# Will this change to a Trainium2 kernel pass its check?

The kernel runs 4 model parts in a row (moonenc, mixerb, ret350, qwenmoe) on the 8 cores of one Trainium2 chip. It is written with Tile and Bass and kept as a source tree under src/, which a build step joins into one file. The check builds it, runs it in the instruction-level simulator with the race detector on, and compares the outputs with a reference. The source before the change passes.

## The change

~~~diff
--- /dev/null
+++ b/src/moonenc/first.py
@@ -0,0 +1,78 @@
+from concourse import bass
+from src.common.mm import accumulate
+from src.common.norms import STATS, inv_sqrt
+from src.common.order import preload, warm
+from src.common.types import ACT, ALU, BF16, F32
+from src.moonenc.config import EPS, GOT, HEAD, KP, KT, TILES, TURNED, WIDTH
+from src.moonenc.qkv import rotate
+FLIP_BANKS, OUT_BANKS, WARM_BANK = (1, 2), (3, 4, 5), 6
+PARTS = (("k", 1), ("q", 0), ("v", 2))
+def load(ctx):
+    act, sp, ins = ctx.nc.scalar, ctx.nc.sync, ctx.ins
+    x, src = ctx.keep("f.x", [128, TILES, WIDTH], BF16), ins["moonenc_x"].rearrange("(k p) c -> p k c", p=128)
+    for j in range(TILES):
+        act.dma_start(out=x[:, j, :], in_=src[:, j, :])
+    w, core = ctx.keep("f.raw", [KP, KT, 3, HEAD], BF16), ctx.core(sp)
+    for name, z in PARTS:
+        sp.dma_start(out=w[:, :, z, :], in_=ins[f"moonenc_w_{name}"][0].rearrange("(k p) n -> p k n", p=KP)[:, :, bass.ds(core * HEAD, HEAD)])
+    gain = ctx.keep("f.gain", [KP, KT], BF16)
+    act.dma_start(out=gain[:], in_=ins["moonenc_g_a"][0].rearrange("(k p) -> p k", p=KP))
+    raw = ctx.keep("f.angles", [128, 2, TILES, TURNED // 2], BF16)
+    for j, key in enumerate(("moonenc_cos", "moonenc_sin")):
+        act.dma_start(out=raw[:, j], in_=ins[key].rearrange("(k p) n -> p k n", p=128))
+def tables(ctx):
+    pool, raw = ctx.nc.gpsimd, ctx.held("f.angles")
+    turn = ctx.keep("f.turn", [128, TILES, 2, TURNED // 2, 2], BF16)
+    for k in range(2):
+        pool.tensor_copy(turn[:, :, 0, :, k], raw[:, 0])
+        pool.tensor_scalar(turn[:, :, 1, :, k], raw[:, 1], -1.0 if k == 0 else 1.0, None, ALU.mult)
+def weights(ctx):
+    gain, raw = ctx.tile("f.gain32", [KP, KT], F32), ctx.held("f.raw")
+    ctx.nc.scalar.activation(gain[:], ctx.held("f.gain")[:], ACT.Copy)
+    w = ctx.keep("f.w", [KP, KT, 3, HEAD], BF16)
+    for k in range(KT):
+        ctx.nc.scalar.activation(w[:, k], raw[:, k], ACT.Copy, scale=gain[:, k : k + 1])
+class Tile:
+    def __init__(self, ctx, j):
+        self.ctx, self.nc, self.j, self.x = ctx, ctx.nc, j, ctx.held("f.x")[:, j, :]
+    def stats(self):
+        v, st = self.nc.vector, self.ctx.tile(f"f.stats{self.j}", [128, STATS + 3], F32)
+        v.bn_stats(st[:, :STATS], self.x)
+        v.bn_aggr(st[:, STATS : STATS + 2], st[:, :STATS])
+        self.mean, self.rstd = st[:, STATS : STATS + 1], st[:, STATS + 2 : STATS + 3]
+        inv_sqrt(self.ctx, self.rstd, st[:, STATS + 1 : STATS + 2], EPS)
+    def center(self):
+        v = self.nc.vector
+        self.h, self.diag = self.ctx.tile(f"f.h{self.j % 2}", [128, WIDTH], BF16), self.ctx.tile(f"f.diag{self.j % 2}", [128, 128], BF16)
+        v.tensor_scalar(self.h[:], self.x, self.mean, None, ALU.subtract)
+        v.tensor_scalar(self.diag[:], self.ctx.held("ident")[:], self.rstd, None, ALU.mult)
+    def flip(self):
+        ps = self.ctx.mem.bank("f.flip", FLIP_BANKS[self.j % 2], [KP, KT, 128], F32)
+        for k in range(KT):
+            accumulate(self.nc, ps[:, k, :], [(self.h[:, KP * k : KP * (k + 1)], self.diag[:])])
+        self.hT = self.ctx.tile(f"f.hT{self.j % 2}", [KP, KT, 128], BF16)
+        self.nc.scalar.activation(self.hT[:], ps[:], ACT.Copy)
+    def products(self):
+        w, got = self.ctx.held("f.w"), self.ctx.held("m.got")
+        ps = self.ctx.mem.bank("f.out", OUT_BANKS[self.j % 3], [128, GOT - 1], F32)
+        accumulate(self.nc, ps[:], [(self.hT[:, k, :], w[:, k].rearrange("p z d -> p (z d)")) for k in range(KT)])
+        out = got[:, self.j, : GOT - 1]
+        self.nc.scalar.activation(out, ps[:], ACT.Copy)
+        both = out[:, : 2 * HEAD].rearrange("p (z d) -> p z d", z=2)
+        rotate(self.ctx, both[:, :, :TURNED], self.ctx.held("f.turn")[:, self.j], f"f.t{self.j % 2}")
+def run(ctx):
+    tiles = [Tile(ctx, j) for j in range(TILES)]
+    preload(ctx, ACT.Exp)
+    weights(ctx)
+    tiles[0].stats()
+    tables(ctx)
+    for j in range(TILES + 1):
+        if j + 1 < TILES:
+            tiles[j + 1].stats()
+        if j < TILES:
+            tiles[j].center()
+            tiles[j].flip()
+        if j:
+            tiles[j - 1].products()
+        warm(ctx, WARM_BANK, 0.4)
+
--- a/src/moonenc/plan.py
+++ b/src/moonenc/plan.py
@@ -1,6 +1,7 @@
 from src.common.stream import rows
 from src.common.types import BF16
 from src.moonenc.config import GOT, HEADS, HEAD, HIDDEN, HT, KP, KT, LAYERS, OWN, TILES, TURNED, WIDTH
+GAINS = ((0, "m"), (1, "a"), (1, "m"))
 STAGES = ["start"] + [f"moonenc.{i}.{s}" for i in range(LAYERS) for s in ("qkv", "attend", "project", "mlp")] + ["moonenc.end"]
 def buffers():
     first, last = "start", "moonenc.end"
@@ -16,8 +17,8 @@
         "m.hT.up": KT * OWN * 2,
         "m.send": HEADS * 3 * HEAD * 2,
         "m.got": TILES * GOT * 2,
-        "m.t1": HEADS * TURNED * 2,
-        "m.t2": HEADS * TURNED * 2,
+        "m.t.1": HEADS * TURNED * 2,
+        "m.t.2": HEADS * TURNED * 2,
         "m.qT": TILES * 256,
         "m.kT": TILES * 256,
         "m.mixN": TILES * HEAD * 2,
@@ -26,13 +27,26 @@
     }
     for k in range(2):
         sizes |= {f"m.negmax{k}": 64, f"m.diag{k}": 256, f"m.prob{k}": TILES * 256, f"m.rec{k}": 64}
-    sizes |= {f"m.gain.{norm}{i}": WIDTH * 2 for norm in "am" for i in range(LAYERS)}
-    return {name: (size, first, last) for name, size in sizes.items()}
+    sizes |= {f"m.gain.{norm}{i}": WIDTH * 2 for i, norm in GAINS}
+    out = {name: (size, first, last) for name, size in sizes.items()}
+    at_start = {
+        "f.x": TILES * WIDTH * 2,
+        "f.raw": KT * 3 * HEAD * 2,
+        "f.w": KT * 3 * HEAD * 2,
+        "f.gain": 64,
+        "f.gain32": 64,
+        "f.angles": TILES * TURNED * 2,
+        "f.turn": TILES * 2 * TURNED * 2,
+    }
+    at_start |= {f"f.stats{j}": 64 for j in range(TILES)}
+    for k in range(2):
+        at_start |= {f"f.h{k}": WIDTH * 2, f"f.diag{k}": 256, f"f.hT{k}": KT * 256, f"f.t{k}.1": 2 * TURNED * 2, f"f.t{k}.2": 2 * TURNED * 2}
+    return out | {name: (size, first, first) for name, size in at_start.items()}
 def loads(i):
     out, stage = [], f"moonenc.{i}."
     def pick(ap):
         return ap[i]
-    for w in ("k", "q", "v"):
+    for w in ("k", "q", "v") if i else ():
         out += rows(stage + w, f"moonenc_w_{w}", KP, KT, WIDTH, stage + "qkv", BF16, pick)
     out += rows(stage + "o", "moonenc_w_o", KP, KT, WIDTH, stage + "project", BF16, pick)
     out += rows(stage + "up", "moonenc_w_up", KP, KT, HIDDEN, stage + "mlp", BF16, pick, lambda ins: ins["moonenc_b_up"][i : i + 1, :])
--- a/src/moonenc/qkv.py
+++ b/src/moonenc/qkv.py
@@ -18,11 +18,11 @@
         accumulate(nc, out[:], [(hT[:, k, :], w[f"moonenc.{i}.{name}"][:, k, :]) for k in range(KT)])
         made = nc.scalar.activation(send[:, :, z, :], out[:].rearrange("p (h e) -> p h e", e=HEAD), ACT.Copy)
         if z < 2:
-            rotate(ctx, send[:, :, z, :TURNED])
+            rotate(ctx, send[:, :, z, :TURNED], ctx.held("m.turn")[:], "m.t")
     ctx.net.scatter("got", send[:].rearrange("p h z e -> p h (z e)"), "R (k i) S d -> S (i R) k d", made, k=TILES)
-def rotate(ctx, x):
-    v, turn, shape = ctx.nc.vector, ctx.held("m.turn"), [OWN, HEADS, TURNED]
-    t1, t2 = ctx.tile("m.t1", shape, BF16), ctx.tile("m.t2", shape, BF16)
+def rotate(ctx, x, turn, tag):
+    v, shape = ctx.nc.vector, list(x.shape)
+    t1, t2 = ctx.tile(f"{tag}.1", shape, BF16), ctx.tile(f"{tag}.2", shape, BF16)
     cos, sin = (turn[:, j].rearrange("p n two -> p (n two)")[:, None, :].to_broadcast(shape) for j in range(2))
     pairs = lambda ap: ap.rearrange("p h (n two) -> p h n two", two=2)
     v.tensor_tensor(t1[:], x, cos, ALU.mult)
--- a/src/moonenc/start.py
+++ b/src/moonenc/start.py
@@ -1,44 +1,40 @@
-from src.common.order import warm
 from src.common.rows import own
-from src.common.types import ACT, ALU, BF16, F32
+from src.common.types import ACT, BF16, F32
 from src.moonenc.config import GOT, HEAD, KP, KT, LAYERS, OWN, TILES, TURNED, WIDTH
-X_BANK, WARM_BANK = 0, 7
-def load(ctx):
-    act, ins = ctx.nc.scalar, ctx.ins
+from src.moonenc.plan import GAINS
+X_BANK = 0
+def load_later(ctx):
+    core, ins = ctx.core(ctx.nc.sync), ctx.ins
     x = ctx.keep("m.x", [OWN, WIDTH], BF16)
-    act.dma_start(out=x[:], in_=own(ins["moonenc_x"], ctx.core(act)))
-    tile, src = gain(ctx, 0, "a")
-    act.dma_start(out=tile[:], in_=src)
+    out = [(x, x[:], own(ins["moonenc_x"], core))]
     raw = ctx.keep("m.turn.raw", [OWN, 2, TURNED // 2], BF16)
     for j, key in enumerate(("moonenc_cos", "moonenc_sin")):
-        act.dma_start(out=raw[:, j, :], in_=own(ins[key], ctx.core(act)))
+        out.append((raw, raw[:, j, :], own(ins[key], core)))
+    for i, norm in GAINS:
+        tile = ctx.keep(f"m.gain.{norm}{i}", [OWN, WIDTH], BF16)
+        out.append((tile, tile[:], ins[f"moonenc_g_{norm}"][i : i + 1, :].partition_broadcast(OWN)[:, 0, :]))
+    line = ctx.keep("m.line", [1, LAYERS, WIDTH], BF16)
+    return out + [(line, line[:], ins["moonenc_b_down"][None])]
+def open_round(ctx, i):
+    got = {"got": ctx.held("m.got")[:, :, : GOT - 1]} if i else {}
+    ctx.net.open(**got, mix=ctx.held("m.mix")[:].rearrange("p (r d) -> p r d", d=HEAD))
+def prepare(ctx):
+    nc = ctx.nc
+    for name in ("m.qT", "m.kT"):
+        nc.gpsimd.memset(ctx.keep(name, [128, TILES * 128], BF16)[:], 0.0)
+    nc.gpsimd.memset(ctx.keep("m.got", [128, TILES, GOT], BF16)[:, :, GOT - 1 :], 1.0)
     ctx.kept["m.hT.up"] = hT = ctx.tile("m.hT.up", [KP + 1, KT, OWN], BF16)
-    act.dma_start(out=hT[KP : KP + 1, 0, :], in_=ctx.held("ones")[:1, :OWN])
-def gain(ctx, i, norm):
-    return ctx.keep(f"m.gain.{norm}{i}", [OWN, WIDTH], BF16), ctx.ins[f"moonenc_g_{norm}"][i : i + 1, :].partition_broadcast(OWN)[:, 0, :]
-def load_later(ctx):
-    out = []
-    for i, norm in ((0, "m"), (1, "a"), (1, "m")):
-        tile, src = gain(ctx, i, norm)
-        out.append((tile, tile[:], src))
-    line = ctx.keep("m.line", [1, LAYERS, WIDTH], BF16)
-    return out + [(line, line[:], ctx.ins["moonenc_b_down"][None])]
-def open_round(ctx):
-    ctx.net.open(got=ctx.held("m.got")[:, :, : GOT - 1], mix=ctx.held("m.mix")[:].rearrange("p (r d) -> p r d", d=HEAD))
-def run(ctx):
-    nc, raw, x = ctx.nc, ctx.held("m.turn.raw"), ctx.held("m.x")
-    got = ctx.keep("m.got", [128, TILES, GOT], BF16)
-    nc.vector.memset(got[:, :, GOT - 1 :], 1.0)
-    for name in ("m.qT", "m.kT"):
-        nc.vector.memset(ctx.keep(name, [128, TILES * 128], BF16)[:], 0.0)
+    nc.scalar.dma_start(out=hT[KP : KP + 1, 0, :], in_=ctx.held("ones")[:1, :OWN])
     ctx.keep("m.mix", [OWN, WIDTH], BF16)
-    open_round(ctx)
+    open_round(ctx, 0)
+def residual(ctx):
     ident = ctx.held("ident")
     res = ctx.kept["m.res"] = ctx.mem.bank("m.res", X_BANK, [OWN, WIDTH], F32)
-    nc.tensor.matmul(res[:], ident[:OWN, :OWN], x[:], start=True, stop=False, skip_group_check=True)
-    warm(ctx, WARM_BANK, 1.0)
-    turn = ctx.keep("m.turn", [OWN, 2, TURNED // 2, 2], BF16)
+    ctx.nc.tensor.matmul(res[:], ident[:OWN, :OWN], ctx.held("m.x")[:], start=True, stop=False, skip_group_check=True)
+def turn(ctx):
+    nc, raw = ctx.nc, ctx.held("m.turn.raw")
+    both = ctx.keep("m.turn", [OWN, 2, TURNED // 2, 2], BF16)
     for k in range(2):
-        nc.scalar.activation(turn[:, 0, :, k], raw[:, 0, :], ACT.Copy)
-        nc.scalar.activation(turn[:, 1, :, k], raw[:, 1, :], ACT.Copy, scale=-1.0 if k == 0 else 1.0)
+        nc.scalar.activation(both[:, 0, :, k], raw[:, 0, :], ACT.Copy)
+        nc.scalar.activation(both[:, 1, :, k], raw[:, 1, :], ACT.Copy, scale=-1.0 if k == 0 else 1.0)
 
--- a/src/qwenmoe/attend.py
+++ b/src/qwenmoe/attend.py
@@ -72,5 +72,5 @@
         if k > 1 and k % HEADS == 1:
             j = ORDER[(k - 2) // HEADS]
             ctx.net.gather(f"mix{j}", mixT[:, j].rearrange("p a n -> p (a n)"), "R p c -> S p R c")
-    warm(ctx, WARM_BANK, 3.4)
+    warm(ctx, WARM_BANK, 2.8)
 
--- a/src/ret350/plan.py
+++ b/src/ret350/plan.py
@@ -3,7 +3,7 @@
 from src.ret350.config import FT, HALF, HEAD_K, HEAD_V, HIDDEN, HT, KT, OWN, PAIRS, ROWS, TILES, WIDTH
 STAGES = ["ret350." + s for s in ("qkvg", "retain", "gate", "project", "up", "down", "end")]
 TABLES, FOLD = "moonenc.1.qkv", "ret350.qkvg"
-GAPS, DECAY = "moonenc.0.attend", "moonenc.1.attend"
+GAPS, DECAY = TABLES, "moonenc.1.attend"
 def buffers():
     tables, fold, (qkvg, retain, gate, project, up, down, end) = TABLES, FOLD, STAGES
     out = {
--- a/src/ret350/retain.py
+++ b/src/ret350/retain.py
@@ -28,7 +28,7 @@
     project(ctx, 0, part, first)
     project(ctx, 1, part, gated(ctx, 1, mix))
     ctx.net.scatter("parts", part[:].rearrange("p r m n -> p r (m n)"), "R p S c -> S p R c")
-    warm(ctx, WARM_BANK, 4.0)
+    warm(ctx, WARM_BANK, 2.6)
 def blend(ctx, t):
     sf, v = ctx.held("r.sf"), ctx.held("r.v")
     mix = ctx.mem.bank("r.mixps", MIX_BANKS[t], [128, HEAD_V], F32)
--- a/src/schedule.py
+++ b/src/schedule.py
@@ -5,44 +5,47 @@
 from src.common.stream import smalls, weave
 from src.common.types import ACT
 from src.mixerb import channels, end as mixerb_end, plan as mixerb_plan, prepare as mixerb_prepare, tokens
-from src.moonenc import attend as moonenc_attend, plan as moonenc_plan, qkv as moonenc_qkv, start as moonenc_start, tail as moonenc_tail
+from src.moonenc import attend as moonenc_attend, first as moonenc_first, plan as moonenc_plan, qkv as moonenc_qkv, start as moonenc_start, tail as moonenc_tail
 from src.qwenmoe import attend as qwenmoe_attend, plan as qwenmoe_plan, prepare as qwenmoe_prepare, project, qkv as qwenmoe_qkv
 from src.ret350 import end as ret350_end, fold, plan as ret350_plan, qkvg, retain, tables, tail
 STAGES = moonenc_plan.STAGES + mixerb_plan.STAGES + ret350_plan.STAGES + qwenmoe_plan.STAGES
-WINDOWS = (1.7, 2.4, 4.0, 2.8, 4.9, 1.0, 6.4, 5.6, 5.2, 99)
+WINDOWS = (3.6, 4.0, 2.8, 4.9, 1.0, 6.4, 5.6, 5.2, 99)
 def start(c):
     consts.make(c)
+    moonenc_first.load(c)
+    moonenc_start.prepare(c)
+    c.stream.window("start", WINDOWS[0])
+    warm(c, 7, 3.2)
+    moonenc_first.run(c)
     mixerb_prepare.clear(c)
     qwenmoe_prepare.clear(c)
-    c.core(c.nc.sync)
-    moonenc_start.load(c)
-    c.stream.window("start", WINDOWS[0])
-    warm(c, 7, 2.6)
-    moonenc_start.run(c)
 def moonenc(c):
     for i in range(2):
-        moonenc_qkv.run(c, i)
-        c.stream.window(f"moonenc.{i}.attend", WINDOWS[1 + 2 * i])
         if i:
+            moonenc_qkv.run(c, i)
+            c.stream.window("moonenc.1.attend", WINDOWS[2])
             vectors.turn(c)
             tables.rotation(c)
             tables.gaps(c)
-        warm(c, 7, 2.2)
+            warm(c, 7, 2.2)
         moonenc_attend.run(c, i)
-        c.stream.window(f"moonenc.{i}.project", WINDOWS[2 + 2 * i])
+        c.stream.window(f"moonenc.{i}.project", WINDOWS[1 + 2 * i])
         if i:
             tables.decay(c)
+        else:
+            moonenc_start.residual(c)
+            moonenc_start.turn(c)
         preload(c, ACT.Gelu_apprx_tanh)
         warm(c, 7, 1.9)
         moonenc_tail.project(c, i)
-        tokens.open_round(c) if i else moonenc_start.open_round(c)
+        tokens.open_round(c) if i else moonenc_start.open_round(c, 1)
         moonenc_tail.mlp(c, i)
 def mixerb(c):
     tokens.norm(c)
-    c.stream.window("mixerb.tokens", WINDOWS[5])
+    c.stream.window("mixerb.tokens", WINDOWS[4])
     qwenmoe_prepare.tables(c)
     tokens.run(c)
-    c.stream.window("mixerb.up", WINDOWS[6])
+    c.stream.window("mixerb.up", WINDOWS[5])
     mixerb_end.open_round(c)
     channels.residual(c)
     channels.hidden(c)
@@ -52,21 +55,21 @@
     qwenmoe_qkv.clear(c)
     mixerb_end.run(c)
 def ret350(c):
-    c.stream.window("ret350.qkvg", WINDOWS[7])
+    c.stream.window("ret350.qkvg", WINDOWS[6])
     fold.run(c, "kq")
     mixerb_end.natural(c)
     qkvg.run(c)
     retain.open_round(c)
     retain.run(c)
     store(c, 1)
-    c.stream.window("ret350.project", WINDOWS[8])
+    c.stream.window("ret350.project", WINDOWS[7])
     tail.residual(c)
     tail.project(c)
     ret350_end.open_round(c)
     tail.hidden(c)
     ret350_end.run(c)
 def qwenmoe(c):
-    c.stream.window("qwenmoe.qkv", WINDOWS[9])
+    c.stream.window("qwenmoe.qkv", WINDOWS[8])
     ret350_end.natural(c)
     for name in "kqv":
         qwenmoe_prepare.fold(c, name, (4, 5, 6, 7))
@@ -83,8 +86,8 @@
     buffers = consts.buffers(STAGES[0], STAGES[-1]) | vectors.buffers(STAGES[0], STAGES[-1])
     buffers |= moonenc_plan.buffers() | mixerb_plan.buffers() | ret350_plan.buffers() | qwenmoe_plan.buffers()
     first, second = moonenc_plan.loads(0), moonenc_plan.loads(1)
-    early = smalls(4, moonenc_start.load_later) + smalls(5, vectors.load) + smalls(4, tables.load)
-    loads = first[:2] + weave(first[2:], early) + weave(second, smalls(8, mixerb_prepare.load) + smalls(6, qwenmoe_prepare.load))
+    early = smalls(7, moonenc_start.load_later) + smalls(5, vectors.load) + smalls(4, tables.load)
+    loads = weave(first, early) + weave(second, smalls(8, mixerb_prepare.load) + smalls(6, qwenmoe_prepare.load))
     loads += mixerb_plan.loads() + ret350_plan.loads() + qwenmoe_plan.loads()
     ctx = Ctx(tc, ins, outs, STAGES, buffers, loads)
     with ctx.stack, tc.manual_schedule():
~~~

## Review

The diff sets GAPS in src/ret350/plan.py to TABLES, the stage moonenc.1.qkv, while src/schedule.py still calls tables.gaps after moonenc_qkv.run of layer 1. Which buffers of src/ret350/plan.py have a lifetime that opens or closes at GAPS, TABLES or DECAY?

~~~text
$ cat -n src/ret350/plan.py | sed -n '1,60p'
1	from src.common.stream import rows
2	from src.common.types import BF16
3	from src.ret350.config import FT, HALF, HEAD_K, HEAD_V, HIDDEN, HT, KT, OWN, PAIRS, ROWS, TILES, WIDTH
4	STAGES = ["ret350." + s for s in ("qkvg", "retain", "gate", "project", "up", "down", "end")]
5	TABLES, FOLD = "moonenc.1.qkv", "ret350.qkvg"
6	GAPS, DECAY = "moonenc.0.attend", "moonenc.1.attend"
7	def buffers():
8	    tables, fold, (qkvg, retain, gate, project, up, down, end) = TABLES, FOLD, STAGES
9	    out = {
10	        "r.cs": (2 * ROWS * 2, tables, qkvg),
11	        "r.cs.own": (2 * HALF * 2, tables, qkvg),
12	        "r.raw": (2 * TILES * PAIRS * 2, "start", tables),
13	        "r.gap": (HALF * 4, GAPS, GAPS),
14	        "r.gap2": (TILES * HALF * 4, GAPS, DECAY),
15	        "r.fade": (TILES * HALF * 4, DECAY, retain),
16	        "r.keep": (TILES * HALF * 2, GAPS, DECAY),
17	        "r.rate": (64, "start", DECAY),
18	        "r.rate32": (64, DECAY, DECAY),
19	        "r.lead": (64, "start", GAPS),
20	        "r.fold.q": (FT * HEAD_K * 2, fold, qkvg),
21	        "r.fold.k": (FT * HEAD_K * 2, fold, qkvg),
22	        "r.x0": (4 * FT * OWN * 2, "mixerb.tokens", qkvg),
23	        "r.x1": (4 * FT * OWN * 2, "mixerb.tokens", qkvg),
24	        "r.xq": (FT * HALF * 2, qkvg, gate),
25	        "r.xv": (FT * ROWS * 2, qkvg, qkvg),
26	        "r.kb": (2 * ROWS * 2, qkvg, qkvg),
27	        "r.qb": (2 * HALF * 2, qkvg, qkvg),
28	        "r.rot": (4 * ROWS * 2, qkvg, qkvg),
29	        "r.qT": (2 * HALF * 2, qkvg, retain),
30	        "r.kT": (2 * ROWS * 2, qkvg, retain),
31	        "r.v": (TILES * HEAD_V * 2, qkvg, retain),
32	        "r.sg": (2 * HEAD_V * 2, retain, gate),
33	        "r.tanh": (HEAD_V * 2, retain, gate),
34	        "r.sf": (TILES * HALF * 2, retain, retain),
35	        "r.part": (KT * HALF * 2, retain, gate),
36	        "r.parts": (KT * HALF * 2, qkvg, project),
37	        "r.sq": (KT * OWN * 2, project, end),
38	        "r.rstd": (64, project, end),
39	        "r.diag": (256, project, end),
40	        "r.near": (KT * OWN * 2, up, end),
41	        "r.hT": (KT * OWN * 2, up, up),
42	        "r.hid": (HT * OWN * 2, up, down),
43	        "y2.T": (KT * OWN * 2, "qwenmoe.qkv", "qwenmoe.qkv"),
44	        "y2.unit": (KT * 32 * 2, end, end),
45	        "y2.own": (2 * WIDTH * 2, "qwenmoe.qkv", "qwenmoe.qkv"),
46	    }
47	    for k in range(2):
48	        out |= {f"r.stats{k}": (64, retain, gate), f"r.mg{k}": (HEAD_V * 2, retain, gate), f"r.mgdiag{k}": (256, retain, gate), f"r.mgT{k}": (4 * 256, retain, gate)}
49	    return out
50	def loads():
51	    fold, (qkvg, retain, gate, project, up, down, _) = FOLD, STAGES
52	    def matrix(name, kt, cols, last):
53	        return rows("ret350." + name, "ret350_w_" + name, 128, kt, cols, last, BF16)
54	    out = matrix("k", KT, HEAD_K, fold) + matrix("q", KT, HEAD_K, fold) + matrix("v", KT, HEAD_V, qkvg) + matrix("g", KT, HEAD_V, gate)
55	    return out + matrix("o", 4, WIDTH, gate) + matrix("up", KT, HIDDEN, up) + matrix("down", HT, WIDTH, down)
~~~

Lines 10 to 19 open r.gap, r.gap2 and r.keep at GAPS, end r.gap and r.lead at GAPS, and end r.raw, r.cs and r.cs.own at or after TABLES. The buffer names lead to src/ret350/tables.py, whose gaps, rotation and decay are called in src/schedule.py. Which engines write and read these buffers, which are kept, and what does gaps need?

~~~text
$ cat -n src/ret350/tables.py | sed -n '1,60p'
1	import numpy as np
2	from concourse import bass, mybir
3	from src.common.types import ACT, ALU, BF16, F32
4	from src.ret350.config import HALF, K_SCALE, OWN, PAIRS, ROWS, TILES
5	BANK = 6
6	def half(ctx, engine):
7	    return ctx.core(engine) % 2
8	def load(ctx):
9	    nc, out = ctx.nc, []
10	    raw = ctx.keep("r.raw", [128, 2, TILES, PAIRS], BF16)
11	    for j, key in enumerate(("ret350_cos", "ret350_sin")):
12	        out.append((raw, raw[:, j], ctx.ins[key].rearrange("(k p) n -> p k n", p=128)))
13	    rate = ctx.keep("r.rate", [128, 1], BF16)
14	    out.append((rate, rate[:], ctx.ins["ret350_log_decay"][:].partition_broadcast(128)))
15	    place = np.arange(ROWS).reshape(TILES, 16, 8).transpose(2, 0, 1).reshape(TILES, 128).T
16	    ahead = nc.inline_tensor(np.ascontiguousarray(np.stack([e * HALF - place for e in range(2)]).astype(np.float32)), name="first_query_minus_key")
17	    lead = ctx.keep("r.lead", [128, TILES], F32)
18	    out.append((lead, lead[:], ahead[bass.ds(half(ctx, nc.sync), 1)].rearrange("a p k -> (a p) k")))
19	    return out
20	def rotation(ctx):
21	    nc, raw = ctx.nc, ctx.held("r.raw")
22	    table, own = ctx.keep("r.cs", [128, 2, 8, OWN], BF16), ctx.keep("r.cs.own", [128, 2, 8, 32], BF16)
23	    for j in range(2):
24	        ps = ctx.mem.bank("r.turned", BANK, [128, TILES, 128], BF16)
25	        for k in range(TILES):
26	            nc.tensor.transpose(ps[:, k, :], raw[:, j, k, :], ctx.held("ident")[:])
27	        nc.scalar.activation(table[:, j].rearrange("p r (k i) -> p r k i", k=TILES), ps[:].rearrange("p k (i r) -> p r k i", r=8), ACT.Copy)
28	        nc.vector.tensor_copy(own[:, j], table[:, j, :, bass.ds(half(ctx, nc.vector) * 32, 32)])
29	def gaps(ctx):
30	    nc, v, lead = ctx.nc, ctx.nc.vector, ctx.held("r.lead")
31	    gap, keep = ctx.keep("r.gap2", [128, TILES, HALF], F32), ctx.keep("r.keep", [128, TILES, HALF], BF16)
32	    count = ctx.tile("r.gap", [128, HALF], mybir.dt.int32)
33	    nc.gpsimd.iota(count[:].rearrange("p (r j i) -> p r j i", r=8, j=2), pattern=[[1, 8], [128, 2], [8, 16]], base=0, channel_multiplier=0)
34	    for k in range(TILES):
35	        v.tensor_scalar(gap[:, k, :], count[:], lead[:, k : k + 1], None, ALU.add)
36	    v.tensor_scalar(keep[:], gap[:], 0.0, K_SCALE, ALU.is_ge, ALU.mult)
37	def decay(ctx):
38	    nc, v, gap, fade = ctx.nc, ctx.nc.vector, ctx.held("r.gap2"), ctx.keep("r.fade", [128, TILES, HALF], F32)
39	    rate = ctx.tile("r.rate32", [128, 1], F32)
40	    v.tensor_copy(rate[:], ctx.held("r.rate")[:])
41	    v.tensor_scalar(gap[:], gap[:], 0.0, None, ALU.max)
42	    nc.scalar.activation(fade[:], gap[:], ACT.Exp, scale=rate[:])
43	    v.tensor_tensor(fade[:], fade[:], ctx.held("r.keep")[:], ALU.mult)
~~~

The third hunk of src/moonenc/plan.py and src/ret350/plan.py give each buffer as a size and two stages, so the place where bytes are assigned decides which tiles may share them. Which file and lines define buffers placement, ctx.tile, ctx.keep, ctx.held, ctx.core, mem.bank and the stream window?

~~~text
$ grep -rnE '^\s*(def|class) |STAGES\b' src/common
src/common/mm.py:1:def accumulate(nc, out, pairs, start=True, stop=True):
src/common/flip.py:3:def flip(ctx, name, bank, x, kp, kt):
src/common/flip.py:9:def flip_scaled(ctx, name, bank, x, kp, kt, diag, line=None):
src/common/flip.py:16:def unflip(ctx, name, bank, xT, kt):
src/common/ctx.py:5:class Ctx:
src/common/ctx.py:6:    def __init__(self, tc, ins, outs, stages, buffers, loads):
src/common/ctx.py:14:    def sems(self, name, n):
src/common/ctx.py:19:    def core(self, engine):
src/common/ctx.py:24:    def tile(self, name, shape, dtype):
src/common/ctx.py:26:    def keep(self, name, shape, dtype):
src/common/ctx.py:29:    def held(self, name):
src/common/arena.py:6:def round_up(n, to=ALIGN):
src/common/arena.py:8:def pack(buffers, place):
src/common/arena.py:21:class Arena:
src/common/arena.py:22:    def __init__(self, tc, stack, stages, buffers):
src/common/arena.py:31:    def _name(self, name):
src/common/arena.py:34:    def tile(self, name, shape, dtype):
src/common/arena.py:38:    def ring_tile(self, name, shape, dtype, at):
src/common/arena.py:41:    def bank(self, name, bank, shape, dtype):
src/common/arena.py:44:def bytes_of(shape, dtype):
src/common/stream.py:8:class Piece:
src/common/stream.py:9:    def __init__(self, name, first, shape, dtype, last, parts):
src/common/stream.py:12:class Small:
src/common/stream.py:14:    def __init__(self, make, k, made):
src/common/stream.py:16:    def parts(self, ctx):
src/common/stream.py:20:def smalls(count, make):
src/common/stream.py:23:def weave(pieces, between):
src/common/stream.py:28:class Weight:
src/common/stream.py:29:    def __init__(self):
src/common/stream.py:31:    def pieces(self):
src/common/stream.py:33:    def __getitem__(self, index):
src/common/stream.py:37:def rows(name, key, kp, kt, cols, last, dtype, pick=lambda ap: ap, extra=None):
src/common/stream.py:41:        def parts(t, ins, a=a, b=b):
src/common/stream.py:48:class Stream:
src/common/stream.py:49:    def __init__(self, ctx, loads):
src/common/stream.py:60:    def _take(self, now):
src/common/stream.py:71:    def window(self, stage, size):
src/common/stream.py:78:    def _section(self, chosen):
src/common/stream.py:92:    def __getitem__(self, name):
src/common/stream.py:94:def run_of(ap):
(75 lines in all)
~~~

src/ret350/tables.py lines 31 to 36 show iota writing r.gap from gpsimd and the vector engine writing r.gap2 and r.keep; the definitions list points to src/common/arena.py lines 6 to 44. How does pack place two buffers whose stages do not meet?

~~~text
$ cat -n src/common/arena.py | sed -n '1,60p'
1	from concourse import bass
2	SBUF_BYTES = 192 * 1024 - 512
3	BANK_BYTES = 2048
4	BANKS = 8
5	ALIGN = 64
6	def round_up(n, to=ALIGN):
7	    return -(-n // to) * to
8	def pack(buffers, place):
9	    placed, top = [], 0
10	    for name, (size, first, last) in sorted(buffers.items(), key=lambda b: (-b[1][0], b[0])):
11	        size, lo, hi = round_up(size), place[first], place[last]
12	        assert lo <= hi, name
13	        at = 0
14	        for start, end, _ in sorted((s, e, n) for s, e, a, b, n in placed if a <= hi and lo <= b):
15	            if at + size <= start:
16	                break
17	            at = max(at, end)
18	        placed.append((at, at + size, lo, hi, name))
19	        top = max(top, at + size)
20	    return {n: s for s, _, _, _, n in placed}, top
21	class Arena:
22	    def __init__(self, tc, stack, stages, buffers):
23	        self.nc = tc.nc
24	        self.place = {name: k for k, name in enumerate(stages)}
25	        self.buffers = buffers
26	        self.offsets, self.work_bytes = pack(buffers, self.place)
27	        self.ring_bytes = (SBUF_BYTES - self.work_bytes) // ALIGN * ALIGN
28	        self.sbuf = stack.enter_context(tc.tile_pool(name="arena", bufs=1))
29	        self.psum = stack.enter_context(tc.tile_pool(name="banks", bufs=1, space=bass.MemoryType.PSUM))
30	        self.count = 0
31	    def _name(self, name):
32	        self.count += 1
33	        return f"{name.replace('.', '_')}_{self.count}"
34	    def tile(self, name, shape, dtype):
35	        size = bytes_of(shape, dtype)
36	        assert size <= round_up(self.buffers[name][0]), (name, size)
37	        return self.sbuf.tile(shape, dtype, name=self._name(name), offset=self.offsets[name])
38	    def ring_tile(self, name, shape, dtype, at):
39	        assert at + bytes_of(shape, dtype) <= self.ring_bytes, name
40	        return self.sbuf.tile(shape, dtype, name=self._name(name), offset=self.work_bytes + at)
41	    def bank(self, name, bank, shape, dtype):
42	        assert bank * BANK_BYTES + bytes_of(shape, dtype) <= BANKS * BANK_BYTES, name
43	        return self.psum.tile(shape, dtype, name=self._name(name), offset=bank * BANK_BYTES)
44	def bytes_of(shape, dtype):
45	    n = 4 if "32" in str(dtype) else 2
46	    for s in shape[1:]:
47	        n *= s
48	    return n
~~~

Pack lines 10 to 18 let buffers with disjoint stage ranges share bytes and line 37 asks Tile for a fixed offset, so the f. buffers, alive at start alone, may share bytes with anything later. The definitions list also points to src/common/stream.py: which loads does a window take, and on which queue?

~~~text
$ cat -n src/common/stream.py | sed -n '1,80p'
1	from src.common.arena import bytes_of, round_up
2	from src.common.order import SYNC
3	PIECE = 400 * 1024
4	FLIGHT = 2.4e6
5	SEMAPHORES = 40
6	STEP = 16
7	RUN = 2048
8	class Piece:
9	    def __init__(self, name, first, shape, dtype, last, parts):
10	        self.name, self.first, self.shape, self.dtype, self.last, self.parts = name, first, shape, dtype, last, parts
11	        self.size = round_up(bytes_of(shape, dtype))
12	class Small:
13	    size = 0
14	    def __init__(self, make, k, made):
15	        self.make, self.k, self.made = make, k, made
16	    def parts(self, ctx):
17	        if not self.made:
18	            self.made += self.make(ctx)
19	        return [self.made[self.k]]
20	def smalls(count, make):
21	    made = []
22	    return [Small(make, k, made) for k in range(count)]
23	def weave(pieces, between):
24	    out, each = [], -(-len(between) // len(pieces))
25	    for k, piece in enumerate(pieces):
26	        out += [piece, *between[each * k : each * (k + 1)]]
27	    return out
28	class Weight:
29	    def __init__(self):
30	        self.tiles = {}
31	    def pieces(self):
32	        return list({tile.name: tile for tile, _ in self.tiles.values()}.values())
33	    def __getitem__(self, index):
34	        part, k, cols = index
35	        tile, j = self.tiles[k]
36	        return tile[part, j, cols]
37	def rows(name, key, kp, kt, cols, last, dtype, pick=lambda ap: ap, extra=None):
38	    step, out = max(1, PIECE // (kp * cols * 2)), []
39	    for a in range(0, kt, step):
40	        b = min(a + step, kt)
41	        def parts(t, ins, a=a, b=b):
42	            src = pick(ins[key]).rearrange("(k p) n -> p k n", p=kp)
43	            cut = kp // 16 * 16
44	            main = [(t[i:j], src[i:j, a:b, :]) for i, j in ((0, cut), (cut, kp)) if i < j]
45	            return main + ([(t[kp : kp + 1, 0, :], extra(ins))] if extra and a == 0 else [])
46	        out.append(Piece(name, a, [kp + 1 if extra and a == 0 else kp, b - a, cols], dtype, last, parts))
47	    return out
48	class Stream:
49	    def __init__(self, ctx, loads):
50	        self.ctx, self.loads, self.weights, self.next, self.flight = ctx, loads, {}, 0, 0
51	        self.sems = [ctx.tc.alloc_semaphore(f"stream{k}") for k in range(SEMAPHORES)]
52	        at, spans, self.at, self.before = 0, [], [], []
53	        for load in loads:
54	            assert load.size <= ctx.mem.ring_bytes
55	            at = 0 if at + load.size > ctx.mem.ring_bytes else at
56	            self.at.append(at)
57	            self.before.append([j for j, (a, b) in enumerate(spans) if a < at + load.size and at < b])
58	            spans.append((at, at + load.size))
59	            at += load.size
60	    def _take(self, now):
61	        k, mem = self.next, self.ctx.mem
62	        if k == len(self.loads) or any(mem.place[self.loads[j].last] >= now for j in self.before[k] if self.loads[j].size):
63	            return None
64	        load, self.next = self.loads[k], k + 1
65	        if isinstance(load, Small):
66	            return self.sems[k % SEMAPHORES], load.parts(self.ctx)
67	        tile = mem.ring_tile(load.name, load.shape, load.dtype, self.at[k])
68	        weight = self.weights.setdefault(load.name, Weight())
69	        weight.tiles |= {load.first + j: (tile, j) for j in range(load.shape[1])}
70	        return self.sems[k % SEMAPHORES], [(tile, out, src) for out, src in load.parts(tile, self.ctx.ins)]
71	    def window(self, stage, size):
72	        left, now, chosen = size * 1e6, self.ctx.mem.place[stage], []
73	        while left > 0 and (one := self._take(now)):
74	            chosen.append(one)
75	            left -= sum(transfer(out) for _, out, _ in one[1])
76	        for a in range(0, len(chosen), SEMAPHORES):
77	            self._section(chosen[a : a + SEMAPHORES])
78	    def _section(self, chosen):
79	        tc, sp, done, issued = self.ctx.tc, self.ctx.nc.sync, {}, []
80	        with tc.tile_critical(name="stream", done=done) as section:
~~~

Stream lines 16 to 19 and 71 to 75 make the tiles of a Small when its window reaches it, even inside the start window, now 3.6 MB. Hazard A: a Small reached there whose buffer opens after start could share bytes with f.x or f.raw. Open as well: PSUM sizes. Which buffers name start or a moonenc stage, and what are the sizes?

~~~text
$ grep -rnE '"start"|"moonenc\.|^[A-Z_0-9, ]*\b(WIDTH|HEADS?|GOT|OWN|KP|KT|TURNED|STATS|EPS|TILES|HIDDEN|LAYERS)\b[A-Z_0-9, ]* = ' src
src/main.py:2:ALL, HEADS = ("core_a", "core_b", "hbm"), ("core_a", "core_b")
src/qwenmoe/config.py:1:ROWS, OWN, TILES = 256, 32, 2
src/qwenmoe/config.py:2:WIDTH = 2048
src/qwenmoe/config.py:4:HEADS, HEAD, HALF = 2, 128, 64
src/qwenmoe/config.py:7:EPS = 1e-6
src/qwenmoe/plan.py:9:        "q.raw": (2 * TILES * 128 * 2, "start", "mixerb.tokens"),
src/qwenmoe/plan.py:10:        "q.b_v": (COLS * 2, "start", qkv),
src/qwenmoe/plan.py:12:        "q.token": (2 * TILES * 4, "start", tables),
src/mixerb/config.py:1:OWN, TILES = 80, 5
src/mixerb/config.py:2:WIDTH, KT = 768, 6
src/mixerb/config.py:6:HIDDEN, HT = 3072, 24
src/mixerb/config.py:8:EPS = 1e-6
src/mixerb/plan.py:8:    start, project = "start", "moonenc.1.project"
src/schedule.py:19:    c.stream.window("start", WINDOWS[0])
src/schedule.py:25:        c.stream.window(f"moonenc.{i}.attend", WINDOWS[1 + 2 * i])
src/schedule.py:32:        c.stream.window(f"moonenc.{i}.project", WINDOWS[2 + 2 * i])
src/ret350/config.py:1:ROWS, OWN, TILES = 512, 64, 4
src/ret350/config.py:2:WIDTH, KT = 1024, 8
src/ret350/config.py:8:HIDDEN, HT = 2048, 16
src/ret350/config.py:10:EPS = 1e-6
src/ret350/plan.py:5:TABLES, FOLD = "moonenc.1.qkv", "ret350.qkvg"
src/ret350/plan.py:6:GAPS, DECAY = "moonenc.0.attend", "moonenc.1.attend"
src/ret350/plan.py:12:        "r.raw": (2 * TILES * PAIRS * 2, "start", tables),
src/ret350/plan.py:17:        "r.rate": (64, "start", DECAY),
src/ret350/plan.py:19:        "r.lead": (64, "start", GAPS),
src/common/norms.py:4:STATS = 6
src/moonenc/config.py:2:LAYERS = 2
src/moonenc/config.py:3:ROWS, OWN, TILES = 640, 80, 5
src/moonenc/config.py:4:WIDTH, HEADS, HEAD = 416, 8, 52
src/moonenc/config.py:5:KP, KT = 104, 4
src/moonenc/config.py:6:HIDDEN, HT = 1664, 13
src/moonenc/config.py:7:TURNED = 32
src/moonenc/config.py:9:EPS = 1e-5
src/moonenc/config.py:10:GOT = 3 * HEAD + 1
src/moonenc/tail.py:11:    nc, mix, wo, res = ctx.nc, ctx.held("m.mix"), ctx.stream[f"moonenc.{i}.o"], ctx.held("m.res")
src/moonenc/tail.py:23:    up, down, hid = w[f"moonenc.{i}.up"], w[f"moonenc.{i}.down"], ctx.tile("m.hid", [128, HT, OWN], BF16)
src/moonenc/plan.py:4:STAGES = ["start"] + [f"moonenc.{i}.{s}" for i in range(LAYERS) for s in ("qkv", "attend", "project", "mlp")] + ["moonenc.end"]
src/moonenc/plan.py:6:    first, last = "start", "moonenc.end"
src/moonenc/plan.py:32:    out, stage = [], f"moonenc.{i}."
src/moonenc/qkv.py:18:        accumulate(nc, out[:], [(hT[:, k, :], w[f"moonenc.{i}.{name}"][:, k, :]) for k in range(KT)])
~~~

The sizes answer the bank question: KT 4 and KP 104 make f.flip [104, 4, 128] F32, 4 x 128 x 4 = 2048 bytes per partition, one bank. The line src/mixerb/plan.py:8 names start. Which lines of src keep tiles, give mixerb buffers the stage start, define a clear or a load, or define the net's open, scatter and gather?

~~~text
$ grep -rnE 'keep\(|, start,|def (open|scatter|gather|clear|load|transfer|inv_sqrt|own|preload|warm)\b' src
src/qwenmoe/prepare.py:7:def load(ctx):
src/qwenmoe/prepare.py:9:    raw = ctx.keep("q.raw", [128, 2, TILES, HEADS, HALF], BF16)
src/qwenmoe/prepare.py:15:    at = ctx.keep("q.token", [128, 2 * TILES], F32)
src/qwenmoe/prepare.py:19:def clear(ctx):
src/qwenmoe/prepare.py:20:    ctx.nc.vector.memset(ctx.keep("q.b_v", [128, COLS], BF16)[:], 0.0)
src/qwenmoe/prepare.py:23:    table = ctx.keep("q.cs", [128, 2, 8, TILES, 16], BF16)
src/qwenmoe/prepare.py:34:    mask = ctx.keep("q.mask", [128, 2, TILES, ROWS], BF16)
src/qwenmoe/prepare.py:39:    diag, gain = ctx.keep("q.gain", [128, 2 * FT, 128], BF16), ctx.held("qwenmoe_g_a")
src/qwenmoe/prepare.py:44:    out = ctx.keep(f"q.fold.{name}", [128, FT, COLS], BF16)
src/qwenmoe/attend.py:9:    mixes = {f"mix{j}": ctx.keep(f"q.mix{j}", [128, 8, HEADS, 128], BF16)[:].rearrange("p r a n -> p r (a n)") for j in range(TILES)}
src/qwenmoe/attend.py:10:    residual = ctx.keep("q.res", [128, TILES, COLS], BF16)
src/qwenmoe/attend.py:11:    results = {f"out{j}": ctx.keep(f"y3.all{j}", [128, 8, COLS], BF16)[:] for j in range(TILES)}
src/qwenmoe/qkv.py:15:    xv = ctx.keep("q.xv", [128, FT, 8, 32], BF16)
src/qwenmoe/qkv.py:17:    rotate(ctx, ctx.keep("q.qT", [128, 2, ROWS], BF16), ctx.held("q.kT"), kq, ctx.held("q.cs"))
src/qwenmoe/qkv.py:20:    v = ctx.keep("q.v", [128, TILES, HEADS, HEAD + 1], BF16)
src/qwenmoe/qkv.py:28:def clear(ctx):
src/qwenmoe/qkv.py:29:    ctx.nc.vector.memset(ctx.keep("q.kT", [128, HEADS, 2, ROWS], BF16)[:], 0.0)
src/mixerb/end.py:10:    halves = {f"x{h}": ctx.keep(f"r.x{h}", [128, 8, KT // 2, NEXT], BF16)[:].rearrange("p r k n -> p r (k n)") for h in range(2)}
src/mixerb/end.py:19:    y = ctx.keep("y1.T", [128, KT, OWN], BF16)
src/mixerb/tokens.py:10:    ctx.net.open(got=ctx.keep("x.got", [128, TILES, SLICE], BF16)[:], mix=ctx.keep("x.mix", [OWN, 8, SLICE], BF16)[:])
src/mixerb/tokens.py:13:    x = ctx.keep("x.keep", [OWN, WIDTH], BF16)
src/mixerb/plan.py:10:        "x.gain": (3 * WIDTH * 2, start, up),
src/mixerb/plan.py:11:        "x.lines": (sum(n for _, _, n in LINES) * 2, start, down),
src/mixerb/plan.py:12:        "x.btd": (OWN * 2, start, up),
src/mixerb/channels.py:13:    x1 = ctx.keep("x.x1", [OWN, WIDTH], BF16)
src/mixerb/prepare.py:6:def clear(ctx):
src/mixerb/prepare.py:8:        ctx.nc.vector.memset(ctx.keep(name, [128, n], BF16)[:], 0.0)
src/mixerb/prepare.py:9:def load(ctx):
src/mixerb/prepare.py:11:    spread = ctx.keep("x.gain", [OWN, 3, WIDTH], BF16)
src/ret350/retain.py:10:    ctx.net.open(parts=ctx.keep("r.parts", [128, 8, KT, 32], BF16)[:].rearrange("p r m n -> p r (m n)"))
src/ret350/retain.py:13:    ctx.keep("r.sg", [128, 2, HEAD_V], BF16)
src/ret350/retain.py:14:    sf = ctx.keep("r.sf", [128, TILES, HALF], BF16)
src/ret350/end.py:9:    ctx.net.open(x=ctx.keep("q.x", [128, 8, KT, NEXT], BF16)[:].rearrange("p r k n -> p r (k n)"))
src/ret350/end.py:19:    own = ctx.keep("y2.own", [OWN, 2, WIDTH], BF16)
src/ret350/tables.py:8:def load(ctx):
src/ret350/tables.py:10:    raw = ctx.keep("r.raw", [128, 2, TILES, PAIRS], BF16)
src/ret350/tables.py:13:    rate = ctx.keep("r.rate", [128, 1], BF16)
src/ret350/tables.py:17:    lead = ctx.keep("r.lead", [128, TILES], F32)
src/ret350/tables.py:22:    table, own = ctx.keep("r.cs", [128, 2, 8, OWN], BF16), ctx.keep("r.cs.own", [128, 2, 8, 32], BF16)
src/ret350/tables.py:31:    gap, keep = ctx.keep("r.gap2", [128, TILES, HALF], F32), ctx.keep("r.keep", [128, TILES, HALF], BF16)
(72 lines in all)
~~~

The list shows mixerb/prepare.py clear at line 6 keeping tiles and load at line 9, so hazard B: load inside the start window before clear; x.gain, x.lines, x.btd and the q.raw group open at start. The net definitions fell outside the printed lines. How does transfer count a load, so that the 3.6 MB end is known, and what orders stream semaphores?

~~~text
$ cat -n src/common/stream.py | sed -n '71,115p'
71	    def window(self, stage, size):
72	        left, now, chosen = size * 1e6, self.ctx.mem.place[stage], []
73	        while left > 0 and (one := self._take(now)):
74	            chosen.append(one)
75	            left -= sum(transfer(out) for _, out, _ in one[1])
76	        for a in range(0, len(chosen), SEMAPHORES):
77	            self._section(chosen[a : a + SEMAPHORES])
78	    def _section(self, chosen):
79	        tc, sp, done, issued = self.ctx.tc, self.ctx.nc.sync, {}, []
80	        with tc.tile_critical(name="stream", done=done) as section:
81	            for sem, parts in chosen:
82	                size, count = sum(transfer(out) for _, out, _ in parts), (sem, STEP * len(parts))
83	                while issued and sum(n for _, n in issued) + size > FLIGHT:
84	                    sp.wait_ge(*issued.pop(0)[0])
85	                for _, out, src in parts:
86	                    sp.dma_start(out=out, in_=src, max_dma_last_dim=run_of(out)).then_inc(sem, STEP)
87	                if size > PIECE // 4:
88	                    issued.append((count, size))
89	                done[count] = [t[:] for t in {t.name: t for t, _, _ in parts}.values()]
90	        if self.ctx.net.sent is not None:
91	            tc.add_manual_dep(section, self.ctx.net.sent.ins.name, SYNC, reason="weights stay behind the exchange")
92	    def __getitem__(self, name):
93	        return self.weights[name]
94	def run_of(ap):
95	    row = 2 * ap.shape[-1]
96	    return row // -(-row // RUN) if len(ap.shape) < 3 or ap.shape[1] == 1 else max(row, RUN)
97	def transfer(ap):
98	    size = 2 * ap.shape[0]
99	    for s in ap.shape[1:]:
100	        size *= s
101	    return size
~~~

Transfer counts two bytes per element, so line 73 ends the start window by bytes; the grouping of semaphores k % 40 is seen, but not what orders their reuse, so hazard C stays open. Hazard D: prepare opens round 0 with mix alone and layer 0 writes m.got locally. Which file in src/common defines open, scatter and gather, and which semaphores do they use?

~~~text
$ grep -rnE 'wait_ge|then_inc|sem_|\.sems\(|self\.sent|tile_critical|def (open|scatter|gather|_?exchange|preload|warm|own|inv_sqrt)|alloc_semaphore|manual_dep|class Net' src/common
src/common/ctx.py:17:            self.kept[key] = [self.tc.alloc_semaphore(f"{name}{k}") for k in range(n)]
src/common/stream.py:51:        self.sems = [ctx.tc.alloc_semaphore(f"stream{k}") for k in range(SEMAPHORES)]
src/common/stream.py:80:        with tc.tile_critical(name="stream", done=done) as section:
src/common/stream.py:84:                    sp.wait_ge(*issued.pop(0)[0])
src/common/stream.py:86:                    sp.dma_start(out=out, in_=src, max_dma_last_dim=run_of(out)).then_inc(sem, STEP)
src/common/stream.py:91:            tc.add_manual_dep(section, self.ctx.net.sent.ins.name, SYNC, reason="weights stay behind the exchange")
src/common/mlp.py:9:    nc, (filled, emptied, summed) = ctx.nc, ctx.sems("mlp", 3)
src/common/mlp.py:11:    with ctx.tc.tile_critical(name="mlp", done=done):
src/common/mlp.py:13:            products(nc, groups).then_inc(filled, 1)
src/common/mlp.py:15:            nc.scalar.wait_ge(filled, b + 1)
src/common/mlp.py:16:            nc.scalar.activation(hid, bank, ACT.Gelu_apprx_tanh).then_inc(emptied, 1)
src/common/mlp.py:18:            nc.tensor.wait_ge(emptied, b + 1)
src/common/mlp.py:20:        last.then_inc(summed, 1)
src/common/order.py:5:def warm(ctx, bank, us):
src/common/order.py:10:def preload(ctx, func):
src/common/rows.py:4:def own(ap, core):
src/common/rows.py:6:def own_line(ap, core):
src/common/exchange.py:10:        self.sent = None
src/common/exchange.py:11:    def open(self, **dsts):
src/common/exchange.py:19:        self.sent = made or self.cc.last_trigger
src/common/exchange.py:36:    def scatter(self, name, src, pattern, made=None, **sizes):
src/common/exchange.py:38:    def gather(self, name, src, pattern, **sizes):
src/common/norms.py:13:def inv_sqrt(ctx, out, x, eps, scale=1.0):
~~~

The list points to src/common/exchange.py: open at line 11, scatter at line 36, gather at line 38, with sent set at line 19 to made or else to the last trigger, and no raw semaphore of its own there. For hazard D, does a round have to hold the same destinations each time?

~~~text
$ cat -n src/common/exchange.py | sed -n '1,50p'
1	from concourse import mybir
2	from concourse.replica_groups import get_cc_xor_peer_info
3	CORES, NODE = 8, 128
4	ALL = [list(range(CORES))]
5	def route(core):
6	    return get_cc_xor_peer_info(core, core % CORES)
7	class Exchange:
8	    def __init__(self, tc):
9	        self.tc, self.block, self.cc, self.due = tc, None, None, {}
10	        self.sent = None
11	    def open(self, **dsts):
12	        assert not self.due, self.due
13	        self.block = self.tc.collective(replica_groups=ALL, shared_outs=list(dsts.values()), sems=len(dsts))
14	        self.cc = self.block.__enter__()
15	        self.due = {name: (dst, sem) for (name, dst), sem in zip(dsts.items(), self.cc.sems)}
16	    def _send(self, name, src, made, **pattern):
17	        dst, arrived = self.due.pop(name)
18	        inc = self.cc.remote_dma_broadcast_einops(dst, src, remote_sem=arrived, **pattern)
19	        self.sent = made or self.cc.last_trigger
20	        self.cc.wait_inc(arrived, inc, acquire=[dst])
21	        self.finish()
22	    def to_first(self, name, transfers):
23	        dst, arrived = self.due.pop(name)
24	        for arm in self.tc.SwitchCoreId([mybir.EngineType.Pool], n=NODE):
25	            rank, to = arm.logical % CORES, route(arm.logical)
26	            pairs = transfers(rank)
27	            for there, here in pairs:
28	                self.cc.remote_dma(there, here, remote_sem=arrived, pid=to.peer_pid, routing_id=to.peer_routing_id, dma_engine_mask=to.peer_dma_mask)
29	            if rank == 0:
30	                engines = sum(bin(route(arm.logical + r).peer_dma_mask).count("1") for r in range(CORES))
31	                self.cc.wait_inc(arrived, len(pairs) * engines, acquire=[dst])
32	        self.finish()
33	    def finish(self):
34	        if not self.due:
35	            self.block.__exit__(None, None, None)
36	    def scatter(self, name, src, pattern, made=None, **sizes):
37	        self._send(name, src, made, rearrange=pattern, sizes=sizes or None)
38	    def gather(self, name, src, pattern, **sizes):
39	        self._send(name, src, None, repeat=pattern, sizes=sizes or None)
~~~

Exchange lines 12, 15, 17 and 34 answer hazard D: a round closes when its due names are sent, so mix alone in round 0 needs one send, and got with mix in round 1 needs both sends. Hazard E, values: token order of own, the z order of q, k, v, and leftover uses of m.t1, m.gain.a0 and m.res. What do the lines of src say of these?

~~~text
$ grep -rnE 'return ap|return .*\[core|"m\.(t1|t2|turn|gain|got|res|hT|mix)|m\.gain|bn_stats\(|for z|scale=[a-z0-9]+\[|place =|net\.(scatter|gather)\("(got|mix)"' src
src/qwenmoe/prepare.py:14:    place = ctx.nc.inline_tensor(np.ascontiguousarray(np.concatenate([natural, by_owner]).T.astype(np.float32)), name="query_and_key_tokens")
src/qwenmoe/attend.py:23:        accumulate(self.nc, self.s[:], [(self.q(z), self.all_k(z)) for z in range(2)] + [(self.ident[:], mask)])
src/qwenmoe/attend.py:30:            pairs = [(self.k(z, t), self.q(z)) for z in range(2)] + [(self.ident[:], mask)]
src/qwenmoe/qkv.py:11:        for z in range(2):
src/qwenmoe/qkv.py:13:        for z in range(2):
src/qwenmoe/qkv.py:37:    for z, op in enumerate((ALU.subtract, ALU.add)):
src/mixerb/tokens.py:14:    nc.scalar.activation(x[:, :FROM], ctx.held("m.res")[:], ACT.Copy)
src/mixerb/tokens.py:22:    ctx.net.scatter("got", h[:], "R (k i) (S c) -> S (i R) k c", made, k=TILES)
src/mixerb/tokens.py:39:    ctx.net.scatter("mix", back[:], "R (i S) k c -> S (k i) R c", made, S=8)
src/ret350/retain.py:17:        accumulate(nc, s[:, k, :], [(kT[:, z, 128 * k : 128 * (k + 1)], qT[:, z, :]) for z in range(2)])
src/ret350/tables.py:15:    place = np.arange(ROWS).reshape(TILES, 16, 8).transpose(2, 0, 1).reshape(TILES, 128).T
src/ret350/tables.py:42:    nc.scalar.activation(fade[:], gap[:], ACT.Exp, scale=rate[:])
src/common/arena.py:24:        self.place = {name: k for k, name in enumerate(stages)}
src/common/rows.py:5:    return ap.rearrange("(j r) c -> r j c", r=CORES)[bass.ds(core, 1)].rearrange("a j c -> (a j) c")
src/common/rows.py:7:    return ap.rearrange("(j r) -> r j", r=CORES)[bass.ds(core, 1)]
src/common/norms.py:9:        v.bn_stats(st[:, STATS * k : STATS * (k + 1)], part)
src/moonenc/tail.py:11:    nc, mix, wo, res = ctx.nc, ctx.held("m.mix"), ctx.stream[f"moonenc.{i}.o"], ctx.held("m.res")
src/moonenc/tail.py:12:    mixT = ctx.tile("m.hT", [KP, KT, OWN], BF16)
src/moonenc/tail.py:18:    nc, w, res, ones = ctx.nc, ctx.stream, ctx.held("m.res"), ctx.held("ones")
src/moonenc/tail.py:19:    h, hT = ctx.tile("m.h", [OWN, WIDTH], BF16), ctx.held("m.hT.up")
src/moonenc/tail.py:20:    diag = center(ctx, "m", h[:], res[:], [res[:]], ctx.held(f"m.gain.m{i}")[:], EPS)
src/moonenc/start.py:12:    raw = ctx.keep("m.turn.raw", [OWN, 2, TURNED // 2], BF16)
src/moonenc/start.py:15:    ctx.kept["m.hT.up"] = hT = ctx.tile("m.hT.up", [KP + 1, KT, OWN], BF16)
src/moonenc/start.py:18:    return ctx.keep(f"m.gain.{norm}{i}", [OWN, WIDTH], BF16), ctx.ins[f"moonenc_g_{norm}"][i : i + 1, :].partition_broadcast(OWN)[:, 0, :]
src/moonenc/start.py:27:    ctx.net.open(got=ctx.held("m.got")[:, :, : GOT - 1], mix=ctx.held("m.mix")[:].rearrange("p (r d) -> p r d", d=HEAD))
src/moonenc/start.py:29:    nc, raw, x = ctx.nc, ctx.held("m.turn.raw"), ctx.held("m.x")
src/moonenc/start.py:30:    got = ctx.keep("m.got", [128, TILES, GOT], BF16)
src/moonenc/start.py:34:    ctx.keep("m.mix", [OWN, WIDTH], BF16)
src/moonenc/start.py:37:    res = ctx.kept["m.res"] = ctx.mem.bank("m.res", X_BANK, [OWN, WIDTH], F32)
src/moonenc/start.py:40:    turn = ctx.keep("m.turn", [OWN, 2, TURNED // 2, 2], BF16)
src/moonenc/plan.py:10:        "m.turn": 2 * TURNED * 2,
src/moonenc/plan.py:11:        "m.turn.raw": TURNED * 2,
src/moonenc/plan.py:15:        "m.hT": KT * OWN * 2,
src/moonenc/plan.py:16:        "m.hT.up": KT * OWN * 2,
src/moonenc/plan.py:18:        "m.got": TILES * GOT * 2,
src/moonenc/plan.py:19:        "m.t1": HEADS * TURNED * 2,
src/moonenc/plan.py:20:        "m.t2": HEADS * TURNED * 2,
src/moonenc/plan.py:23:        "m.mixN": TILES * HEAD * 2,
src/moonenc/plan.py:24:        "m.mix": WIDTH * 2,
src/moonenc/plan.py:29:    sizes |= {f"m.gain.{norm}{i}": WIDTH * 2 for norm in "am" for i in range(LAYERS)}
(52 lines in all)
~~~

src/common/rows.py:5 answers the token order: own takes token 8j + r, which with the got pattern (i R), k equals k*128 + p. The z order and leftovers in attend are not shown yet. Hazard F: the late m.res in bank 0 against attend banks. Which lines of src/moonenc name banks, held tiles and the z order?

~~~text
$ grep -rnE 'BANK|net\.|held\(|for z|for name|\.tile\(|zip\(|rotate|kept\[|tensor_tensor|got\[' src/moonenc
src/moonenc/tail.py:9:FLIP_BANKS, UP_BANKS, PER_BANK, WARM_BANK = (1, 2), (3, 4, 5), 6, 6
src/moonenc/tail.py:11:    nc, mix, wo, res = ctx.nc, ctx.held("m.mix"), ctx.stream[f"moonenc.{i}.o"], ctx.held("m.res")
src/moonenc/tail.py:12:    mixT = ctx.tile("m.hT", [KP, KT, OWN], BF16)
src/moonenc/tail.py:13:    nc.scalar.activation(mixT[:], flip(ctx, "m.flip", FLIP_BANKS[0], mix, KP, KT)[:], ACT.Copy)
src/moonenc/tail.py:14:    warm(ctx, WARM_BANK, 0.5)
src/moonenc/tail.py:16:    warm(ctx, WARM_BANK, 1.5)
src/moonenc/tail.py:18:    nc, w, res, ones = ctx.nc, ctx.stream, ctx.held("m.res"), ctx.held("ones")
src/moonenc/tail.py:19:    h, hT = ctx.tile("m.h", [OWN, WIDTH], BF16), ctx.held("m.hT.up")
src/moonenc/tail.py:20:    diag = center(ctx, "m", h[:], res[:], [res[:]], ctx.held(f"m.gain.m{i}")[:], EPS)
src/moonenc/tail.py:21:    nc.vector.tensor_copy(hT[:KP], flip_scaled(ctx, "m.flip", FLIP_BANKS[1], h, KP, KT, diag)[:])
src/moonenc/tail.py:22:    warm(ctx, WARM_BANK, 0.5)
src/moonenc/tail.py:23:    up, down, hid = w[f"moonenc.{i}.up"], w[f"moonenc.{i}.down"], ctx.tile("m.hid", [128, HT, OWN], BF16)
src/moonenc/tail.py:24:    line, rows = ctx.held("m.line"), lambda k: slice(0, KP + (k == 0))
src/moonenc/tail.py:26:    for b, m0 in enumerate(range(0, HT, PER_BANK)):
src/moonenc/tail.py:27:        ms = range(m0, min(m0 + PER_BANK, HT))
src/moonenc/tail.py:28:        ps = ctx.mem.bank("m.up", UP_BANKS[b], [128, len(ms), OWN], F32)
src/moonenc/tail.py:37:    warm(ctx, WARM_BANK, 1.5)
src/moonenc/start.py:5:X_BANK, WARM_BANK = 0, 7
src/moonenc/start.py:15:    ctx.kept["m.hT.up"] = hT = ctx.tile("m.hT.up", [KP + 1, KT, OWN], BF16)
src/moonenc/start.py:16:    act.dma_start(out=hT[KP : KP + 1, 0, :], in_=ctx.held("ones")[:1, :OWN])
src/moonenc/start.py:27:    ctx.net.open(got=ctx.held("m.got")[:, :, : GOT - 1], mix=ctx.held("m.mix")[:].rearrange("p (r d) -> p r d", d=HEAD))
src/moonenc/start.py:29:    nc, raw, x = ctx.nc, ctx.held("m.turn.raw"), ctx.held("m.x")
src/moonenc/start.py:31:    nc.vector.memset(got[:, :, GOT - 1 :], 1.0)
src/moonenc/start.py:32:    for name in ("m.qT", "m.kT"):
src/moonenc/start.py:36:    ident = ctx.held("ident")
src/moonenc/start.py:37:    res = ctx.kept["m.res"] = ctx.mem.bank("m.res", X_BANK, [OWN, WIDTH], F32)
src/moonenc/start.py:39:    warm(ctx, WARM_BANK, 1.0)
src/moonenc/plan.py:30:    return {name: (size, first, last) for name, size in sizes.items()}
src/moonenc/attend.py:6:FLIP_BANKS, S_BANK, ST_BANKS, MIX_BANK = (5, 6, 3, 4), 1, (3, 5), 7
src/moonenc/attend.py:9:        self.ctx, self.nc, self.got = ctx, ctx.nc, ctx.held("m.got")
src/moonenc/attend.py:10:        self.qT, self.kT = ctx.held("m.qT"), ctx.held("m.kT")
src/moonenc/attend.py:11:        self.out = ctx.tile("m.mixN", [128, TILES, HEAD], BF16)
src/moonenc/attend.py:16:        for bank, (out, z, a, b, copy) in zip(FLIP_BANKS, parts):
src/moonenc/attend.py:19:                nc.tensor.transpose(ps[:, k - a, :], self.got[:, k, HEAD * z : HEAD * (z + 1)], ctx.held("ident")[:])
src/moonenc/attend.py:24:        s = self.s[j] = self.ctx.mem.bank("m.s", S_BANK, [128, 2, 512], F32)
src/moonenc/attend.py:31:        st = self.st[j] = self.ctx.mem.bank("m.st", ST_BANKS[j % 2], [128, TILES, 128], F32)
src/moonenc/attend.py:37:            self.nc.tensor.matmul(self.st[j][:, lo:hi, :], self.ctx.held("ones")[:], wide, start=False, stop=True, skip_group_check=True)
src/moonenc/attend.py:39:        prob = self.prob[j] = self.ctx.tile(f"m.prob{j % 2}", [128, TILES, 128], BF16)
src/moonenc/attend.py:42:        mix = self.mix[j] = self.ctx.mem.bank("m.mixps", MIX_BANK, [128, HEAD + 1], F32)
src/moonenc/attend.py:43:        accumulate(self.nc, mix[:], [(self.prob[j][:, k, :], self.got[:, k, 2 * HEAD : GOT]) for k in range(TILES)])
(60 lines in all)
~~~

The last lines show attend naming banks 1 and 3 to 7, with m.s over banks 1 and 2, and reading v at 2*HEAD, so bank 0 stays clear for the late m.res. The q and k halves in qkv.py were not printed, nor was the reuse of stream semaphores inside tile_critical. The question for the check is whether those open points hold on the changed kernel.

## Verdict

1. Layer 0 now computes q, k and v for one head on each core, without the got exchange; GAPS moves to moonenc.1.qkv.
2. Memory: arena.py:10-18 shares bytes across disjoint stages. The f. buffers end at start and are read in first.run, before the clears. The r.lead, r.raw, r.gap, r.gap2 and r.keep ranges (plan.py:12-19) now match rotation, gaps and decay (tables.py:20-43).
3. Loads: o and up 5 x 346112 + 3328, down 1384448, moonenc smalls 273024, tables 263424 give 3654784 bytes. stream.py:73 stops at 3.6 MB, so layer 1 and the mixerb load likely stay behind the clears; down's 128-row layout and the vectors sizes were not read.
4. Exchange: exchange.py:12-34 closes a round when its due names are sent; round 0 holds mix alone, round 1 got and mix.
5. Banks: f.flip is 4 x 128 x 4 = 2048 bytes, one bank; attend.py:6 names banks 1, 3 to 7, and m.s spans 1 and 2, so bank 0 is clear.
6. Values: rows.py:5 gives token 8j + r, which agrees with k*128 + p; v at 2*HEAD agrees with attend.py:43. The q and k order was not read.
7. Weighing most and open: semaphore k % 40 reuse (stream.py:66-70). Both totals are 10 + 16 and 13 + 13 loads, so later indices do not move; likely harmless. The strided gain load is open too.

Forecast: passes.

## The check

~~~text
tile_stack_moonenc_mixerb_ret350_qwenmoe.py: 45 modules, 1611 lines
Relative error of output 0 in the simulator: 5.863e-03
Relative error of output 1 in the simulator: 6.733e-03
Relative error of output 2 in the simulator: 9.588e-03
Relative error of output 3 in the simulator: 1.041e-02
1 passed
~~~

## What the pass rests on

The check printed 1 passed with errors up to 1.041e-02, so the open points did no harm. In first.py the loop calls flip(j) before products(j - 1), so two f.hT buffers carry the pipeline. How does Tile treat a new tile at a fixed offset over a tile that is still to be read?

~~~text
$ grep -rnE 'offset.*(tile|overlap|release)|overlap.*(tile|release)|waiting for tile slot|potentially conflicting|auto.?release|def (tile|release|manual_schedule)\b' lib/concourse
(library or docs, not printed)
~~~

The grep pointed to a live tiles overlap message near line 3614 of lib/concourse/tile_autobufs.py and an offset comment at line 77 of lib/concourse/tensor_handle.pyi; the rule itself was not shown. What do the doc pages say of tiles placed by offset?

~~~text
$ grep -rnE 'offset=|slot|releas|overlap.*tile|stale|same bytes' docs
(library or docs, not printed)
~~~

The docs grep showed a line in docs/SKILL.md that names placed tiles for tiles never live together. The first grep named line 111 of lib/concourse/tile_rust.pyi, where a pool's tile is declared. What does that declaration say of offset, of waiting on earlier overlapping tiles, and of a read through the older one?

~~~text
$ cat -n lib/concourse/tile_rust.pyi | sed -n '108,186p'
(library or docs, not printed)
~~~

The declaration takes an offset argument and says nothing of waits or of an older tile's readers. The first grep also named line 1581 of lib/concourse/tile.py, where a method called tile is defined in Python. Does its text say what a tile placed over a still readable tile does: wait for its end, or leave the older one to be overwritten?

~~~text
$ cat -n lib/concourse/tile.py | sed -n '1581,1660p'
(library or docs, not printed)
~~~

Those lines covered single-tile pools and did not show the rule for placed tiles. The first grep also named manual_schedule at line 667 of lib/concourse/tile_rust.pyi, which schedule.py opens. In first.py stats(j + 1) precedes center(j) on the vector engine. Does the text say how order and tile release interact there?

~~~text
$ cat -n lib/concourse/tile_rust.pyi | sed -n '664,735p'
(library or docs, not printed)
~~~

The declarations name generate_releases, so releases are likely made from the last use of a tile, but the lines did not state the wait. The patch gives all five Tile objects the one buffer f.stats0. Does the build then find stats(1) ahead of center(0) on the vector engine, or does the kernel run and read other bytes?

One statistics buffer per token tile, f.stats0 to f.stats4, lets run call stats(j + 1) before center(j); bn_stats and the operations of center are on the vector engine. With f.stats0 shared, bn_stats of tile 1 needs the slot of tile 0, whose last reader, the tensor_scalar of f.diag in center(0), stands behind it on the same engine. In manual_schedule the vector order likely stays as written, so the slot is never released and the build should report a deadlock waiting for the tile slot.

~~~diff
--- a/src/moonenc/first.py
+++ b/src/moonenc/first.py
@@ -36,7 +36,7 @@
     def __init__(self, ctx, j):
         self.ctx, self.nc, self.j, self.x = ctx, ctx.nc, j, ctx.held("f.x")[:, j, :]
     def stats(self):
-        v, st = self.nc.vector, self.ctx.tile(f"f.stats{self.j}", [128, STATS + 3], F32)
+        v, st = self.nc.vector, self.ctx.tile("f.stats0", [128, STATS + 3], F32)
         v.bn_stats(st[:, :STATS], self.x)
         v.bn_aggr(st[:, STATS : STATS + 2], st[:, :STATS])
         self.mean, self.rstd = st[:, STATS : STATS + 1], st[:, STATS + 2 : STATS + 3]
~~~

deadlock: at the build, Tile's scheduler should stop with a deadlock waiting for a tile slot at the second f.stats0 tile, whose bn_stats stands ahead of center(0) on the vector engine; no core should run.

~~~text
tile_stack_moonenc_mixerb_ret350_qwenmoe.py: 45 modules, 1611 lines
E   concourse.bass_interp.DeadlockException: Deadlock detected!
E   Tile f_stats0_42_261 (needed by I-262, InstBNStats from src/moonenc/first.py:40) is waiting for a slot of tag 'offset=43456 bytes=64 bufs=1 align_bytes=32' of pool 'arena' (bufs=1); all of that tag's slots are held by f_stats0_40_251.
E   If the tiles on a line above must be live at the same time, raise bufs= for their tag or give some of them another tag.
E   If tiles on the same bytes must be live at the same time, give one of them other bytes, for example with offset= or a larger ring window.
Core 0 deadlocked waiting for tile slot f_stats0_42_261 (space=SB, bytes=8192, tag=Some("offset=43456 bytes=64 bufs=1 align_bytes=32_arena_95")) in I-262
(cores stuck: [0]; every core's waits and its program are in check.log)
1 failed
~~~

## Why

In src/moonenc/first.py, run calls stats(j + 1) before center(j). The bn_stats of the next tile thus precedes, on the vector engine, the tensor_scalar operations that read the current tile's mean and rstd. src/moonenc/first.py gives each of the five tiles its own buffer, f.stats0 to f.stats4, and that version passed. With f.stats0 for all five, Tile's scheduler stopped the build: InstBNStats, I-262, waited for a slot held by the earlier tile f_stats0_40_251. This isolates the statistics buffers alone; no run isolates the GAPS stage, the round without got, the stream semaphores or the other f. buffers. In these runs, one statistics buffer shared by successive tiles failed where the next tile's write stood ahead of the current tile's last reads on the same engine; separate buffers held in that order.

Read before the verdict: src/ret350/plan.py:1-60, src/ret350/tables.py:1-60, src/common/arena.py:1-60, src/common/stream.py:1-80, src/common/stream.py:71-115, src/common/exchange.py:1-50.
